# Will this change to a Trainium2 kernel pass its check?

The kernel runs 4 model parts in a row (aimv2, gmlpb, mamba370, rnnt) on the 8 cores of one Trainium2 chip. It is written with Tile and Bass and kept as a source tree under src/, which a build step joins into one file. The check builds it, runs it in the instruction-level simulator with the race detector on, and compares the outputs with a reference. The source before the change passes.

## The change

~~~diff
--- a/src/aimv2/dense.py
+++ b/src/aimv2/dense.py
@@ -1,6 +1,7 @@
 from src.aimv2.down import first_out, first_sums
 from src.aimv2.gate_up import gate_up
 from src.aimv2.project import norm, project
+from src.common import vectors
 from src.common.dims import ACT, GELU, LN_EXP, SILU
 from src.common.pe import warm
 from src.common.section import finished, section
@@ -12,7 +13,6 @@
 def dense(k):
     nc = k.nc
     with section(k, "aimv2_dense"):
-        k.act(nc.scalar.activation(k["hf"][:], k["hdt"][:, 1, :], ACT.Exp))
         added, c = project(k)
         k.pe.hold(nc.sync, c)
         rows = constants(k, k.io[0])
@@ -25,6 +25,8 @@
         for _ in range(2):
             copied = turn.copy(nc.scalar, k.act)
         def behind(g):
+            if g == 0:
+                vectors.turn(k, k.bank[6:8])
             if g in ISSUE:
                 k.stream.issue(ISSUE[g])
             if g == 1:
@@ -33,6 +35,7 @@
                 weights.fold(k, g - 2)
         ready = gate_up(k, ready, behind)
         nc.scalar.preload_act_table_set(LN_EXP)
+        k.act(nc.scalar.activation(k["hf"][:], k["hdt"][:, 1, :], ACT.Exp))
         copied[0].hold(nc.tensor, copied[1])
         k.dve.hold(nc.tensor, ready)
         first_sums(k, 0, k.bank[4])
--- a/src/common/exchange.py
+++ b/src/common/exchange.py
@@ -10,6 +10,7 @@
             sizes = {name: int(n) for name, n in (s.split("=") for s in sizes)}
             count = cc.remote_dma_broadcast_einops(out, src, remote_sem=sem, sizes=sizes or None, **{how: pattern})
             cc.wait_inc(sem, count, acquire=[out])
+        return cc.last_trigger
 def to_first(k, *sets):
     with k.tc.collective(replica_groups=CORES, shared_outs=[s[0] for s in sets], sems=len(sets), stream="outputs", alternate_barrier_sems=True) as cc:
         for arm in k.tc.SwitchCoreId([mybir.EngineType.Pool], n=128):
--- a/src/schedule.py
+++ b/src/schedule.py
@@ -1,9 +1,8 @@
 from src.aimv2 import loads as aimv2_loads
 from src.aimv2.attention import attention
 from src.aimv2.dense import dense
-from src.common import exchange, outputs, vectors
+from src.common import exchange, outputs
 from src.common.dims import AB, ABC
-from src.common.section import section
 from src.gmlpb import loads as gmlpb_loads
 from src.gmlpb.dense_out import dense_out
 from src.gmlpb.spatial import spatial
@@ -27,8 +26,6 @@
     attention(k)
     turn = "R e S t -> S e R t"
     exchange.send(k, (k["recv1a"][:], k["send1a"][:], turn), (k["recv1b"][:], k["send1b"][:], turn))
-    with section(k, "vectors"):
-        vectors.turn(k, k.bank[4:6])
     dense(k)
     exchange.send(k, (k["recv2"][:], k["gvn"][:].rearrange("p (s f) -> p s f", s=8), "R t S f -> S t R f"))
     spatial(k)
@@ -36,8 +33,9 @@
     dense_out(k)
     exchange.send(k, (k["recv4"][:], k["send4"][:], "R p q l -> S p R q l"))
     sequence(k)
-    exchange.send(k, (k["recv5"][:], k["send5"][:], "R p S f l -> S p R f l"))
-    y1, first = outputs.gather(k, ("y1_all", k["y1"][:]), ("y0_first", k["y0_0"][:]))
+    sent = exchange.send(k, (k["recv5"][:], k["send5"][:], "R p S f l -> S p R f l"))
+    with k.tc.issue_after(sent.ins):
+        y1, first = outputs.gather(k, ("y1_all", k["y1"][:]), ("y0_first", k["y0_0"][:]))
     last(k)
     rest, = outputs.gather(k, ("y0_rest", k["y0_1"][:]))
     outputs.store(k, outs[1], y1, ABC)
~~~

## Review

The change moves vectors.turn into dense's callback and delays the hf activation. It touches src/aimv2/dense.py first. What stands in the unchanged dense function, and which banks, waits and tiles does it use around the moved calls?

~~~text
$ cat -n src/aimv2/dense.py | sed -n '1,70p'
1	from src.aimv2.down import first_out, first_sums
2	from src.aimv2.gate_up import gate_up
3	from src.aimv2.project import norm, project
4	from src.common.dims import ACT, GELU, LN_EXP, SILU
5	from src.common.pe import warm
6	from src.common.section import finished, section
7	from src.gmlpb import dense_in
8	from src.gmlpb.loads import constants
9	from src.gmlpb.position import Turn
10	from src.mamba370 import weights
11	ISSUE = {1: "down01", 2: "win1", 3: "win0", 5: "wout1"}
12	def dense(k):
13	    nc = k.nc
14	    with section(k, "aimv2_dense"):
15	        k.act(nc.scalar.activation(k["hf"][:], k["hdt"][:, 1, :], ACT.Exp))
16	        added, c = project(k)
17	        k.pe.hold(nc.sync, c)
18	        rows = constants(k, k.io[0])
19	        k.stream.issue("wpg")
20	        k.stream.take(nc.vector)
21	        turn = Turn(k)
22	        turn.tiles(k.bank[4:6])
23	        ready = norm(k, added, c)
24	        nc.scalar.preload_act_table_set(SILU)
25	        for _ in range(2):
26	            copied = turn.copy(nc.scalar, k.act)
27	        def behind(g):
28	            if g in ISSUE:
29	                k.stream.issue(ISSUE[g])
30	            if g == 1:
31	                weights.halves(k)
32	            if 2 <= g <= 4:
33	                weights.fold(k, g - 2)
34	        ready = gate_up(k, ready, behind)
35	        nc.scalar.preload_act_table_set(LN_EXP)
36	        copied[0].hold(nc.tensor, copied[1])
37	        k.dve.hold(nc.tensor, ready)
38	        first_sums(k, 0, k.bank[4])
39	        ready = first_out(k, 0, k.bank[4])
40	        turn.tiles([k.bank[b] for b in (5, 7, 3, 6)])
41	        warm(k, k.bank[0], 4)
42	        ready = dense_in.norm_in(k, ready, [k.bank[4]])
43	        nc.scalar.preload_act_table_set(GELU)
44	        for engine, lane in ((nc.scalar, k.act), (nc.scalar, k.act), (nc.vector, k.dve), (nc.vector, k.dve)):
45	            copied = turn.copy(engine, lane)
46	        k.io[0].hold(nc.tensor, rows)
47	        k.io[0].hold(nc.vector, rows)
48	        done = dense_in.second_half(k, ready, k.bank[0:3])
49	        nc.scalar.preload_act_table_set(LN_EXP)
50	        c = dense_in.norm_second(k, done)
51	        ready = dense_in.rstd_second(k, c)
52	        send = dense_in.scale_second(k, ready)
53	        finished(k, "gvn", (k.dve, send))
54	        nc.scalar.preload_act_table_set(GELU)
55	        banks = [k.bank[b] for b in (3, 6, 7, 5)]
56	        copied[0].hold(nc.tensor, copied[1])
57	        k.act.hold(nc.tensor, done[0])
58	        counts = dense_in.first_half(k, banks)
59	        k.act.hold(nc.tensor, done[2])
60	        turn.tiles(k.bank[0:2])
61	        dense_in.gelu_first(k, counts, banks)
62	        for _ in range(2):
63	            turned = turn.copy(nc.vector, k.dve)
64	        last = warm(k, k.bank[4], 14)
65	        finished(k, ["wposT", "bank0", "bank1"], turned, (k.pe, last))
66	        finished(k, "bank2", (k.act, done[2]), (k.pe, last))
~~~

The change moves vectors.turn to another place and other banks. What does src/common/vectors.py read and write?

~~~text
$ cat -n src/common/vectors.py | sed -n '1,70p'
1	import concourse.bass as bass
2	from src.common.arena import CONST
3	from src.common.dims import BF16, F32
4	from src.common.pe import flip, flip_out
5	FIRST = {"gmlpb_g_a0": 0, "gmlpb_b_a0": 4, "mamba370_g_a": 8, "mamba370_g_o": 16, "taps": 32, "rnnt_g_m": 48, "rnnt_b_m": 52, "rnnt_b_mup": 56}
6	ROWS = 72
7	PLAN = {
8	    "rows": (CONST + 3488, [ROWS, 128], BF16),
9	    "cols": (CONST + 3744, [128, ROWS], F32),
10	    "urows": (CONST + 4032, [16, 96], BF16),
11	    "ucols": (CONST + 4224, [96, 16], F32),
12	    "skip": (CONST + 4288, [128, 2], BF16),
13	    "hdt": (CONST + 4320, [128, 2, 4], BF16),
14	    "hf": (CONST + 4352, [128, 4], F32),
15	    "h0": (CONST + 4384, [128, 128], BF16),
16	    "ghalf": (CONST + 4640, [128, 4], F32),
17	}
18	def column(k, name, n):
19	    return k["cols"][:, FIRST[name]:FIRST[name] + n]
20	def load(k, lane):
21	    nc, ins, rows = k.nc, k.ins, k["rows"]
22	    start, pid = nc.gpsimd.dma_start, nc.gpsimd.partition_id()
23	    for name, lo in FIRST.items():
24	        if name != "taps":
25	            src = ins[name].rearrange("(k p) -> k p", p=128)
26	            lane.dma(start(out=rows[lo:lo + src.shape[0], :], in_=src))
27	    taps, lo = ins["mamba370_taps"], FIRST["taps"]
28	    for f in range(2):
29	        lane.dma(start(out=rows[lo + 4 * f:lo + 4 * f + 4, :], in_=taps[:, bass.ds(pid * 256 + 128 * f, 128)]))
30	        lane.dma(start(out=rows[lo + 8 + 4 * f:lo + 12 + 4 * f, :], in_=taps[:, 2048 + 128 * f:2176 + 128 * f]))
31	    lane.dma(start(out=k["urows"][:], in_=ins["gmlpb_b_in0"][0:1536].rearrange("(u p) -> u p", p=96)))
32	    for h in range(4):
33	        out = k["skip"][64 * (h % 2):64 * (h % 2) + 64, h // 2:h // 2 + 1]
34	        lane.dma(start(out=out, in_=ins["mamba370_skip"][h:h + 1].partition_broadcast(64), allow_slow_non_contiguous=True))
35	    for i, n in enumerate(("dt_bias", "a_log")):
36	        lane.dma(start(out=k["hdt"][:, i, :], in_=ins[f"mamba370_{n}"].partition_broadcast(128)))
37	    for g in range(4):
38	        lane.dma(start(out=k["h0"][32 * g:32 * g + 6, :], in_=ins["rnnt_h0"][:, 128 * g:128 * g + 128]))
39	    return lane.n
40	def turn(k, banks):
41	    view, c = flip(k, banks[0], k["rows"], ROWS, 1)
42	    flip_out(k, k["cols"][:].unsqueeze(1), view, c)
43	    view, c = flip(k, banks[1], k["urows"], 16, 1, 96)
44	    flip_out(k, k["ucols"][:].unsqueeze(1), view, c)
~~~

vectors.turn flips rows and urows through banks[0] and banks[1] into cols and ucols, lines 40 to 44. What does section do on entry and at its end, since the change drops section "vectors"?

~~~text
$ cat -n src/common/section.py | sed -n '1,27p'
1	from contextlib import contextmanager
2	@contextmanager
3	def section(k, name):
4	    for lane in k.lanes:
5	        lane.restart()
6	    k.stream.restart()
7	    k.used, k.early, done = {}, {}, {}
8	    with k.tc.tile_critical(name=name, done=done):
9	        yield
10	        ends = [(lane, lane.n) for lane in k.lanes if lane.n and lane not in k.loose]
11	        for tensor_name, tensor in k.used.items():
12	            for lane, count in k.early.get(tensor_name, ends):
13	                done.setdefault((lane.sem, count), []).append(tensor[:])
14	        for lane in k.lanes:
15	            if lane.n:
16	                done.setdefault((lane.sem, lane.n), [])
17	    k.used = None
18	def finished(k, names, *at):
19	    for n in [names] if isinstance(names, str) else names:
20	        k.early[n] = at
21	def behind(k):
22	    t = k["scrap"]
23	    k.dve(k.nc.vector.memset(t[0:1, 0:1], 0.0))
24	    k.act(k.nc.scalar.copy(t[32:33, 0:1], k["eps"][32:33, :]))
25	    if k.pool.n:
26	        k.pool.hold(k.nc.gpsimd)
27	        k.pool(k.nc.gpsimd.memset(t[64:65, 0:1], 0.0))
~~~

vectors.turn calls flip and flip_out from src/common/pe.py. Which engines do they use, and which lanes do they hold and return?

~~~text
$ cat -n src/common/pe.py | sed -n '1,38p'
1	from src.common.dims import ALU, BF16
2	def flip(k, bank, src, n, tiles, width=128):
3	    step = 1024 // tiles
4	    ps = bank[:].bitcast(BF16).rearrange("p (t n) -> p t n", n=step)
5	    for t in range(tiles):
6	        last = k.nc.tensor.transpose(ps[0:width, t, 0:n], src[:, width * t:width * t + width], k["ident"][0:n, 0:n])
7	    return ps[0:width, :, 0:n], k.pe(last)
8	def flip_out(k, out, view, count, cols=None):
9	    k.pe.hold(k.nc.vector, count)
10	    if cols is None:
11	        return k.dve(k.nc.vector.tensor_copy(out, view))
12	    tiles = view.shape[1]
13	    for t in range(tiles):
14	        last = k.nc.vector.tensor_scalar(out[:, t, :], view[:, t, :], cols[:, t:t + 1], cols[:, tiles + t:tiles + t + 1], ALU.mult, ALU.add)
15	    return k.dve(last)
16	class Feed:
17	    def __init__(self, *pieces):
18	        self.queue = list(pieces)
19	    def add(self, *pieces):
20	        self.queue += pieces
21	    def take(self, n=1):
22	        for i in range(n):
23	            while self.queue:
24	                try:
25	                    next(self.queue[0])
26	                    break
27	                except StopIteration:
28	                    self.queue.pop(0)
29	            else:
30	                return i
31	        return n
32	    def drain(self):
33	        while self.take():
34	            pass
35	def warm(k, bank, n, columns=512):
36	    for _ in range(n):
37	        last = k.nc.tensor.matmul(bank[:, 0:columns], k["ones"][:], k["ones"][:, 0:1].to_broadcast([128, columns]), start=True, stop=True)
38	    return k.pe(last)
~~~

The callback behind(g) is passed to gate_up at line 34 of src/aimv2/dense.py. When is it called, and which banks does gate_up use at that time?

~~~text
$ cat -n src/aimv2/gate_up.py | sed -n '1,42p'
1	from src.aimv2.config import HID_GROUPS
2	from src.common.dims import ACT, ALU, OWN
3	from src.common.lanes import Ring
4	def _weight(k, which, f):
5	    if f < 20:
6	        name = f"{('gate', 'up')[which]}{f // 4}"
7	        return name, k[name][:, :, 128 * (f % 4):128 * (f % 4) + 128]
8	    return "gu5", k["gu5"][:, which, :, 128 * (f - 20):128 * (f - 20) + 128]
9	def gate_up(k, ready, behind):
10	    nc, pe, act, dve = k.nc, k.pe, k.act, k.dve
11	    h2T, hid = k["h2T"], k["hid"]
12	    banks = Ring([(k.bank[2 * i], k.bank[2 * i + 1]) for i in range(2)])
13	    dve.hold(nc.tensor, ready)
14	    read, sg_read = {}, {}
15	    for g, (f0, cnt) in enumerate(HID_GROUPS):
16	        pair = banks.take(nc.tensor)
17	        for which in range(2):
18	            for i in range(cnt):
19	                name, w = _weight(k, which, f0 + i)
20	                k.stream.ready(nc.tensor, name)
21	                for kt in range(8):
22	                    last = nc.tensor.matmul(pair[which][:, OWN * i:OWN * i + OWN], w[:, kt, :], h2T[:, kt, :], start=kt == 0, stop=kt == 7)
23	            c = pe(last)
24	            for i in range(cnt):
25	                f = f0 + i
26	                if f % 4 == 3 and f < 20 or f == 21:
27	                    name, _ = _weight(k, which, f)
28	                    if name != "gu5" or which:
29	                        k.stream.release(name, pe, c)
30	            read[which] = c
31	        sg = k[f"sg{g % 2}"]
32	        view = [p[:, 0:OWN * cnt].rearrange("p (i t) -> p i t", t=OWN) for p in pair]
33	        pe.hold(nc.scalar, read[0])
34	        if g >= 2:
35	            dve.hold(nc.scalar, sg_read[g - 2])
36	        c = act(nc.scalar.activation(sg[:, 0:cnt], view[0], ACT.Silu))
37	        act.hold(nc.vector, c)
38	        pe.hold(nc.vector, read[1])
39	        sg_read[g] = dve(nc.vector.tensor_tensor(hid[:, f0:f0 + cnt], sg[:, 0:cnt], view[1], ALU.mult))
40	        banks.give((act, c), (dve, sg_read[g]))
41	        behind(g)
42	    return dve.n
~~~

Section turns used tensors into end waits, and gate_up calls behind(0) after group 0 while its ring holds banks 0 to 3. Hazards to follow: cols read by weights without a wait, banks 6 and 7 before flip, hf read early. Which engines do weights.halves and weights.fold use, and what do they read?

~~~text
$ cat -n src/mamba370/weights.py | sed -n '1,23p'
1	from src.common.dims import ALU
2	from src.common.vectors import column
3	def halves(k):
4	    taps = column(k, "taps", 16)
5	    k.dve(k.nc.vector.tensor_scalar(taps, taps, 0.5, None, ALU.mult))
6	    k.dve(k.nc.vector.tensor_scalar(k["ghalf"][:], column(k, "mamba370_g_a", 8)[:, 4:8], 0.5, None, ALU.mult))
7	def fold(k, part):
8	    nc, dve, wf, cols = k.nc, k.dve, k["wf"], column(k, "mamba370_g_a", 8)
9	    name, src, n = ("wpg", k["wpg"], 260) if part == 2 else ("wzv", k["wzv"][:, part], 256)
10	    k.stream.ready(nc.vector, name)
11	    lo, g, half = 256 * part, k["ghalf"][:] if part == 0 else cols[:, 4:8], (0.5, ALU.mult) if part == 0 else (None,)
12	    for kt in range(4):
13	        last = nc.vector.tensor_scalar(wf[:, kt, lo:lo + n], src[:, kt, 0:n], cols[:, kt:kt + 1], half[0], ALU.mult, *half[1:])
14	    dve(last)
15	    dve.hold(nc.vector)
16	    for kt in range(4):
17	        last = nc.vector.scalar_tensor_tensor(wf[:, kt, lo:lo + n], src[:, kt + 4, 0:n], g[:, kt:kt + 1], wf[:, kt, lo:lo + n], ALU.mult, ALU.add)
18	    k.stream.release(name, dve, dve(last), last=part > 0)
19	def tap_diagonals(k):
20	    nc = k.nc
21	    for j in range(16):
22	        last = nc.vector.tensor_scalar(k["dtap"][:, j, :], k["ident"][:], column(k, "taps", 16)[:, j:j + 1], None, ALU.mult)
23	    k.dve(last)
~~~

Banks 6 and 7 are written by PE in behind(0). Which banks do project and norm use, and what makes PE wait for their readers?

~~~text
$ cat -n src/aimv2/project.py | sed -n '1,56p'
1	from src.common.dims import ABC, ACT, ALU, D
2	from src.common.pe import flip, flip_out
3	from src.common.norms import rstd
4	from src.common.section import finished
5	def project(k):
6	    nc, pe, dve = k.nc, k.pe, k.dve
7	    x0, x1 = k["x1_0"], k["x1_1"]
8	    out = []
9	    for n in range(2):
10	        for h in range(8):
11	            k.stream.ready(nc.tensor, f"wo{h // 4}")
12	            last = nc.tensor.matmul(k.bank[n][0:ABC, :], k["recv1a"][:, h, :], k[f"wo{h // 4}"][:, h % 4, 512 * n:512 * n + 512], start=h == 0, stop=h == 7)
13	        pe.hold(nc.vector, pe(last))
14	        cols = slice(512 * n, 512 * n + 512)
15	        out.append(dve(nc.vector.tensor_tensor(x0[:, cols], k.bank[n][0:ABC, :], k["xo_0"][:, cols], ALU.add)))
16	    for h in range(8):
17	        for n in range(2):
18	            last = nc.tensor.matmul(k.bank[2][D * n:D * n + D, :], k["recv1b"][:, h, :], k[f"wo{h // 4}"][:, h % 4, 512 * n:512 * n + 512], start=h == 0, stop=h == 7)
19	    c = pe(last)
20	    for j in range(2):
21	        k.stream.release(f"wo{j}", pe, c)
22	    return out, c
23	def norm(k, added, c):
24	    nc, pe, act, dve, st = k.nc, k.pe, k.act, k.dve, k["stats2"]
25	    x0, x1, h0, h1 = k["x1_0"], k["x1_1"], k["h2_0"], k["h2_1"]
26	    for n in range(2):
27	        dve.hold(nc.scalar, added[n])
28	        cols = slice(512 * n, 512 * n + 512)
29	        act(nc.scalar.activation(h0[:, cols], x0[:, cols], ACT.Square, scale=1 / 32, accum_out=st[0:ABC, n:n + 1]))
30	    act.hold(nc.vector)
31	    total = dve(nc.vector.tensor_tensor(st[0:ABC, 2:3], st[0:ABC, 0:1], st[0:ABC, 1:2], ALU.add))
32	    ready = rstd(k, st[0:ABC, 3:4], st[0:ABC, 2:3], [(dve, total)])
33	    pe.hold(nc.vector, c)
34	    added1 = dve(nc.vector.tensor_tensor(x1[:], k.bank[2][:], k["xo_1"][:], ALU.add))
35	    act.hold(nc.vector, ready)
36	    scaled = [dve(nc.vector.scalar_tensor_tensor(h0[:, 512 * n:512 * n + 512], x0[:, 512 * n:512 * n + 512], st[0:ABC, 3:4], k["gm_0"][:, 512 * n:512 * n + 512],
37	                                                 ALU.mult, ALU.mult)) for n in range(2)]
38	    dve.hold(nc.scalar, added1)
39	    dve_fold = act(nc.scalar.activation(h1[:], x1[:], ACT.Square, scale=1 / 32, accum_out=st[:, 4:5]))
40	    act.hold(nc.tensor, dve_fold)
41	    c = pe(nc.tensor.matmul(k.bank[3][:, 0:1], k["fold"][:], st[:, 4:5], start=True, stop=True))
42	    ready = rstd(k, st[:, 5:6], k.bank[3][:, 0:1], [(pe, c)])
43	    h2T = k["h2T"]
44	    for n in range(2):
45	        dve.hold(nc.tensor, scaled[n])
46	        view, c = flip(k, k.bank[6 + n], h0[:, 512 * n:512 * n + 512], ABC, 4)
47	        last = flip_out(k, h2T[:, 4 * n:4 * n + 4, 0:ABC], view, c)
48	    act.hold(nc.vector, ready)
49	    c = dve(nc.vector.scalar_tensor_tensor(h1[:], x1[:], st[:, 5:6], k["gm_1"][:], ALU.mult, ALU.mult))
50	    dve.hold(nc.tensor, c)
51	    finished(k, ["xo_0", "xo_1", "gm_0", "gm_1"], (dve, c))
52	    view, c = flip(k, k.bank[0], h1[:], 128, 4)
53	    pe.hold(nc.vector, c)
54	    for n in range(2):
55	        last = nc.vector.tensor_copy(h2T[:, 4 * n:4 * n + 4, ABC:ABC + D], view[:, :, D * n:D * n + D])
56	    return dve(last)
~~~

The change moves the writes of hf, cols and ucols. Where in src/ are hf, hdt, cols, ucols, column, rows, urows and vectors used?

~~~text
$ grep -rnE '"hf"|"hdt"|"cols"|"ucols"|column\(|"rows"|"urows"|vectors|"ident"|loose' src
src/main.py:6:from src.common.vectors import PLAN as VECTORS
src/aimv2/dense.py:15:        k.act(nc.scalar.activation(k["hf"][:], k["hdt"][:, 1, :], ACT.Exp))
src/aimv2/attention.py:7:from src.common import consts, vectors
src/aimv2/attention.py:74:        rows = vectors.load(k, vector_lane)
src/aimv2/attention.py:91:        finished(k, list(vectors.PLAN), (vector_lane, rows))
src/aimv2/scores.py:30:            last = nc.vector.tensor_scalar(k["diag"][:, t, :], k["ident"][:], k["nm"][:, t0 + t:t0 + t + 1], None, ALU.mult)
src/aimv2/attend.py:55:            last = nc.tensor.transpose(ps[:, 128 * t:128 * t + 128], k["mixn"][:, t, :], k["ident"][:])
src/schedule.py:4:from src.common import exchange, outputs, vectors
src/schedule.py:30:    with section(k, "vectors"):
src/schedule.py:31:        vectors.turn(k, k.bank[4:6])
src/common/section.py:10:        ends = [(lane, lane.n) for lane in k.lanes if lane.n and lane not in k.loose]
src/common/kit.py:25:        self.loose = set(self.io)
src/common/stream.py:12:        k.loose |= set(self.lane)
src/common/consts.py:4:    "ident": (CONST, [128, 128], BF16),
src/common/consts.py:34:    return _diagonals(k, "ident", 1.0)
src/common/vectors.py:8:    "rows": (CONST + 3488, [ROWS, 128], BF16),
src/common/vectors.py:9:    "cols": (CONST + 3744, [128, ROWS], F32),
src/common/vectors.py:10:    "urows": (CONST + 4032, [16, 96], BF16),
src/common/vectors.py:11:    "ucols": (CONST + 4224, [96, 16], F32),
src/common/vectors.py:13:    "hdt": (CONST + 4320, [128, 2, 4], BF16),
src/common/vectors.py:14:    "hf": (CONST + 4352, [128, 4], F32),
src/common/vectors.py:18:def column(k, name, n):
src/common/vectors.py:19:    return k["cols"][:, FIRST[name]:FIRST[name] + n]
src/common/vectors.py:21:    nc, ins, rows = k.nc, k.ins, k["rows"]
src/common/vectors.py:31:    lane.dma(start(out=k["urows"][:], in_=ins["gmlpb_b_in0"][0:1536].rearrange("(u p) -> u p", p=96)))
src/common/vectors.py:36:        lane.dma(start(out=k["hdt"][:, i, :], in_=ins[f"mamba370_{n}"].partition_broadcast(128)))
src/common/vectors.py:41:    view, c = flip(k, banks[0], k["rows"], ROWS, 1)
src/common/vectors.py:42:    flip_out(k, k["cols"][:].unsqueeze(1), view, c)
src/common/vectors.py:43:    view, c = flip(k, banks[1], k["urows"], 16, 1, 96)
src/common/vectors.py:44:    flip_out(k, k["ucols"][:].unsqueeze(1), view, c)
src/common/pe.py:6:        last = k.nc.tensor.transpose(ps[0:width, t, 0:n], src[:, width * t:width * t + width], k["ident"][0:n, 0:n])
src/gmlpb/dense_in.py:4:from src.common.vectors import column
src/gmlpb/dense_in.py:20:    return flip_out(k, k["ghT"][:], view, c, column(k, "gmlpb_g_a0", 8))
src/gmlpb/dense_in.py:75:            last = k.nc.scalar.activation(k["uT"][:, u0 + i, :], banks[g][0:ABC, TILE * i:TILE * i + TILE], ACT.Gelu_apprx_tanh, bias=k["ucols"][:, u0 + i:u0 + i + 1])
src/gmlpb/position.py:21:                last = k.nc.tensor.transpose(ps[:, c], k[f"wpp{t}"][:, c, :], k["ident"][0:ABC, 0:ABC])
src/mamba370/link.py:9:            last = nc.tensor.transpose(ps[:, 256 * r + 128 * f:256 * r + 128 * f + 128], k["u"][:, f, 128 * r:128 * r + 128], k["ident"][:])
src/mamba370/steps.py:12:    c = dve(nc.vector.tensor_tensor(xb[:], bank[:, 0:16].rearrange("p (r h) -> p r h", r=4), wide(k["hdt"][:, 0, :]), ALU.add))
src/mamba370/steps.py:24:    return dve(nc.vector.scalar_tensor_tensor(da[:], dt[:], -1.0, wide(k["hf"][:]), ALU.mult, ALU.mult))
src/mamba370/steps.py:44:        last = nc.tensor.transpose(rows[0:12, 128 * r:128 * r + 128], parts[:, r, :], k["ident"][:])
src/mamba370/own.py:5:from src.common.vectors import column
(52 lines in all)
~~~

halves and fold run on nc.vector and read cols, the tensor flip_out now writes on the same engine; halves has no dve.hold before that read. Which pages speak of same-engine order in the race detector?

~~~text
$ grep -rnE '[Ss]ame[- ]engine|own engine|[Ii]n[- ]order|program order|race detect' docs
(library or docs, not printed)
~~~

The grep in docs pointed to 02-vector-engine.md lines 325 to 354 on same-engine reads and held instructions. Is cols' copy ordered before the tensor_scalar of halves without a semaphore?

~~~text
$ cat -n docs/trainium-docs/engines/02-vector-engine.md | sed -n '318,372p'
(library or docs, not printed)
~~~

Line 325 of the page leaves it to the author of raw bass code to write the semaphore for a same-engine data dependency. The callbacks' halves still lacks a dve wait for cols, and fold(0) reads cols before its hold at line 15. How does src/mamba370/steps.py order consecutive vector reads of just-written tiles, and where is hf read?

~~~text
$ cat -n src/mamba370/steps.py | sed -n '1,47p'
1	from src.common.dims import ACT, ALU, BF16
2	from src.mamba370.config import DT, T
3	def wide(t):
4	    return t.unsqueeze(1).to_broadcast([128, 4, 4])
5	def step_sizes(k, bank):
6	    nc, pe, act, dve = k.nc, k.pe, k.act, k.dve
7	    xb, ab = k["xb"], k["ab"]
8	    for r in range(4):
9	        for kt in range(4):
10	            last = nc.tensor.matmul(bank[:, 4 * r:4 * r + 4], k["mhT"][:, kt, 128 * r:128 * r + 128], k["wf"][:, kt, DT:DT + 4], start=kt == 0, stop=kt == 3)
11	    pe.hold(nc.vector, pe(last))
12	    c = dve(nc.vector.tensor_tensor(xb[:], bank[:, 0:16].rearrange("p (r h) -> p r h", r=4), wide(k["hdt"][:, 0, :]), ALU.add))
13	    dve.hold(nc.scalar, c)
14	    for func, extra in ((ACT.Abs, {}), (ACT.Exp, {"scale": -1.0}), (ACT.Ln, {"bias": 1.0})):
15	        act.hold(nc.scalar)
16	        c = act(nc.scalar.activation(ab[:], (xb if func is ACT.Abs else ab)[:], func, **extra))
17	    return c
18	def softplus(k, ready):
19	    nc, dve = k.nc, k.dve
20	    xb, ab, da, dt = k["xb"], k["ab"], k["da"], k["dtc"]
21	    k.act.hold(nc.vector, ready)
22	    dve(nc.vector.scalar_tensor_tensor(dt[:], xb[:], 0.0, ab[:], ALU.max, ALU.add))
23	    dve.hold(nc.vector)
24	    return dve(nc.vector.scalar_tensor_tensor(da[:], dt[:], -1.0, wide(k["hf"][:]), ALU.mult, ALU.mult))
25	def running_sum(k, ready, bank, row_bank):
26	    nc, pe, act, dve = k.nc, k.pe, k.act, k.dve
27	    da, runp, parts = k["da"][:].rearrange("p r h -> p (r h)"), k["runp"], k["parts"]
28	    dve.hold(nc.tensor, ready)
29	    nc.tensor.matmul(bank[:, 16:32], k["causalf"][:], da, start=True, stop=False, skip_group_check=True)
30	    for r in (3, 2, 1):
31	        last = nc.tensor.matmul(bank[:, 32 - 4 * r:32], k["onef"][:].to_broadcast([128, 128]), da[:, 0:4 * r], start=False, stop=r == 1, skip_group_check=True)
32	    pe.hold(nc.vector, pe(last))
33	    total = bank[:, 16:32].rearrange("p (r h) -> p r h", r=4)
34	    dve(nc.vector.tensor_copy(parts[:, :, 0:4], total))
35	    dve.hold(nc.vector)
36	    dve(nc.vector.tensor_tensor(runp[:], total, parts[:, :, 0:4], ALU.subtract))
37	    dve.hold(nc.vector)
38	    dve(nc.vector.tensor_copy(parts[:, :, 4:8], runp[:]))
39	    dve.hold(nc.vector)
40	    c = dve(nc.vector.tensor_tensor(parts[:, :, 8:12], runp[:], parts[:, :, 4:8], ALU.subtract))
41	    dve.hold(nc.tensor, c)
42	    rows = row_bank[:].bitcast(BF16)
43	    for r in range(4):
44	        last = nc.tensor.transpose(rows[0:12, 128 * r:128 * r + 128], parts[:, r, :], k["ident"][:])
45	    pe.hold(nc.scalar, pe(last))
46	    copied = act(nc.scalar.copy(k["run3"][:], rows[0:12, 0:T]))
47	    return copied, dve(nc.vector.tensor_scalar(k["runc"][:], total, -1.0, None, ALU.mult))
~~~

src/mamba370/steps.py waits with dve.hold(nc.vector) before a vector read of a fresh vector output at lines 23, 35, 37 and 39, and reads hf at line 24, in a later stage. The detector's code for same-engine pairs was not seen. Does the check report the pair of vectors.turn's cols copy and the cols reads of halves?

## Verdict

1. The change moves vectors.turn into behind(0) of gate_up on banks 6 and 7, moves the hf Exp behind gate_up, and queues the gather behind the last send.
2. Banks 6 and 7: norm's flips (project.py 46) are read by vector copies. gate_up line 13 holds PE for norm's last vector count; gate_up uses banks 0 to 3. The next turn.tiles on 7 and 6 follows k.dve.hold(nc.tensor, ready), dense.py 37, with dve.n. This hazard is closed.
3. hf: the listed reader is steps.py 24, in a later stage; section.py 10 to 16 gives the end counts. This hazard is closed as far as read.
4. cols: section "vectors" ended before dense, so Tile ordered cols before its readers. Now flip_out copies cols on nc.vector in behind(0), and halves reads taps and mamba370_g_a from cols on nc.vector in behind(1). Between them nc.vector waits for PE and for ACT; the ACT wait at g 1 rests on PE, since lines 34 and 35 hold dve from g 2, for sg_read[0], counted before the copy. No dve.hold(nc.vector) stands there. fold(0) also reads cols before its hold at line 15.
5. The vector page, line 325, leaves the semaphore for a same-engine data dependency to the author of raw bass code. This weighs most: the detector likely reports a data race.

Forecast: data race.

## The check

~~~text
tile_stack_aimv2_gmlpb_mamba370_rnnt.py: 50 modules, 1948 lines
E   concourse.bass_interp.WorkerRaceCondition: Worker process crashed during simulation: 1 (exit code 1), 2 (exit code 1), 3 (exit code 1), 4 (exit code 1), 5 (exit code 1), 6 (exit code 1), 7 (exit code 1), 8 (exit code 1)
E   Worker 1 raised bass_rust.RaceCondition: Single-core race (core 0)
E   READ(timed_kernel/cols_1417) without proper synchronization with prior op WRITE(timed_kernel/cols_1417) which is DVE instruction #102, but this READ is only synchronized with DVE instructions through #100.
E   Prior Instruction I-1419 : DVE TensorCopy wait:S[pe]>=108 out=[dt.float32@timed_kernel/cols_1417_set:[[72, 128], [1, 72]]] in=[dt.bfloat16@bank6_set:[[1024, 128], [1, 72]]]  update:S[dve]++1 layer=timed_kernel
E   Current Instruction I-1484 : DVE TensorScalarPtr out=[dt.float32@timed_kernel/cols_1417_set+32:[[72, 128], [1, 16]]] in=[dt.float32@timed_kernel/cols_1417_set+32:[[72, 128], [1, 16]], 0.5] op0=AluOpType.mult reverse0=False op1=AluOpType.bypass reverse1=False apply_transpose=False is_tensor_scalar_addr=False is_scalar_tensor_tensor=False is_tensor_tensor_scan=False negate_second_output=False  update:S[dve]++1 layer=timed_kernel
E   Prior WRITE AP: PhysicalAccessPattern(ap=[[72, 128], [1, 72]], offset=0, dtype=dt.float32, dynamic_ap_info=None, memref='timed_kernel/cols_1417', memsetref='timed_kernel/cols_1417_set', shape_register=None, bass_ap=None)
E   Current READ AP: PhysicalAccessPattern(ap=[[72, 128], [1, 16]], offset=32, dtype=dt.float32, dynamic_ap_info=None, memref='timed_kernel/cols_1417', memsetref='timed_kernel/cols_1417_set', shape_register=None, bass_ap=None)
E   Shadow view of prior WRITE:798
E   Shadow view of current READ:858
E   Prior Instruction Traceback:
E     File "test_sim_stack_aimv2_gmlpb_mamba370_rnnt.py", line 1161, in test_tile_stack_aimv2_gmlpb_mamba370_rnnt
E       _rtest()
E     File "test_sim_stack_aimv2_gmlpb_mamba370_rnnt.py", line 867, in test_tile_stack_aimv2_gmlpb_mamba370_rnnt
E       _ret = tile_stack_aimv2_gmlpb_mamba370_rnnt_kernel(tc, ins, outs)
E     File "src/main.py:26, in tile_stack_aimv2_gmlpb_mamba370_rnnt_kernel
E       schedule__run(k)
E     File "src/schedule.py:29, in schedule__run
E       aimv2_dense__dense(k)
E     File "src/aimv2/dense.py:36, in aimv2_dense__dense
E       ready = aimv2_gate_up__gate_up(k, ready, behind)
E     File "src/aimv2/gate_up.py:41, in aimv2_gate_up__gate_up
E       behind(g)
E     File "src/aimv2/dense.py:29, in behind
E       common_vectors__turn(k, k.bank[6:8])
E     File "src/common/vectors.py:42, in common_vectors__turn
E       common_pe__flip_out(k, k["cols"][:].unsqueeze(1), view, c)
E     File "src/common/pe.py:11, in common_pe__flip_out
E       return k.dve(k.nc.vector.tensor_copy(out, view))
E   Current Instruction Traceback:
E     File "test_sim_stack_aimv2_gmlpb_mamba370_rnnt.py", line 1161, in test_tile_stack_aimv2_gmlpb_mamba370_rnnt
E       _rtest()
E     File "test_sim_stack_aimv2_gmlpb_mamba370_rnnt.py", line 867, in test_tile_stack_aimv2_gmlpb_mamba370_rnnt
E       _ret = tile_stack_aimv2_gmlpb_mamba370_rnnt_kernel(tc, ins, outs)
E     File "src/main.py:26, in tile_stack_aimv2_gmlpb_mamba370_rnnt_kernel
E       schedule__run(k)
E     File "src/schedule.py:29, in schedule__run
E       aimv2_dense__dense(k)
E     File "src/aimv2/dense.py:36, in aimv2_dense__dense
E       ready = aimv2_gate_up__gate_up(k, ready, behind)
E     File "src/aimv2/gate_up.py:41, in aimv2_gate_up__gate_up
...
E     File "src/mamba370/weights.py:5, in mamba370_weights__halves
E       k.dve(k.nc.vector.tensor_scalar(taps, taps, 0.5, None, common_dims__ALU.mult))
E   caused by RuntimeError: in instruction I-1484: OpDebugInfo(OpDebugInfoData { op_name: None, tensorizer_id: None, filename: Some("tile_stack_aimv2_gmlpb_mamba370_rnnt.py"), lineno: Some(1085), bass_funcname: Some("mamba370_weights__halves"), kernel_name: Some("test_tile_stack_aimv2_gmlpb_mamba370_rnnt:timed_kernel"), 
E   (The other workers' errors are in this exception's `raised`, and on stderr.)
1 failed
~~~

## Finding the cause

The check answers yes: it reports the DVE write of cols at vectors.py line 42 and the unordered DVE read at weights.py line 5. The cure may be a dve.hold(nc.vector) in halves. Where in src/ are halves, fold and vectors.turn called?

~~~text
$ grep -rnE 'halves\(|\.fold\(|vectors\.turn|tap_diagonals\(|column\(' src
src/aimv2/dense.py:29:                vectors.turn(k, k.bank[6:8])
src/aimv2/dense.py:33:                weights.halves(k)
src/aimv2/dense.py:35:                weights.fold(k, g - 2)
src/schedule.py:46:    outputs.store_halves(k, outs[3], outputs.gather_halves(k, k["y3"]))
src/common/outputs.py:16:def gather_halves(k, y3):
src/common/outputs.py:21:def store_halves(k, out, halves):
src/common/vectors.py:18:def column(k, name, n):
src/gmlpb/dense_in.py:20:    return flip_out(k, k["ghT"][:], view, c, column(k, "gmlpb_g_a0", 8))
src/gmlpb/dense_out.py:30:        tap_diagonals(k)
src/mamba370/own.py:17:    nc, m, g = k.nc, k["recv5"][:].rearrange("p c f l -> p (c f) l"), column(k, "mamba370_g_o", 16)
src/mamba370/weights.py:3:def halves(k):
src/mamba370/weights.py:4:    taps = column(k, "taps", 16)
src/mamba370/weights.py:6:    k.dve(k.nc.vector.tensor_scalar(k["ghalf"][:], column(k, "mamba370_g_a", 8)[:, 4:8], 0.5, None, ALU.mult))
src/mamba370/weights.py:8:    nc, dve, wf, cols = k.nc, k.dve, k["wf"], column(k, "mamba370_g_a", 8)
src/mamba370/weights.py:19:def tap_diagonals(k):
src/mamba370/weights.py:22:        last = nc.vector.tensor_scalar(k["dtap"][:, j, :], k["ident"][:], column(k, "taps", 16)[:, j:j + 1], None, ALU.mult)
src/rnnt/mlp.py:52:    g, b = column(k, "rnnt_g_m", 4), column(k, "rnnt_b_m", 4)
src/rnnt/mlp.py:58:    nc, pe, act, dve, bias = k.nc, k.pe, k.act, k.dve, column(k, "rnnt_b_mup", 16)
~~~

The gather under issue_after stayed open in the review, as the run stopped in the race before it was settled. Where is _queue_behind defined in lib/concourse?

~~~text
$ grep -rnE 'def _queue_behind|_queue_behind\(' lib/concourse
(library or docs, not printed)
~~~

In dense, first_sums and first_out are called after the moved Exp that writes hf. Do src/aimv2/down.py lines 1 to 28 add waits that cover ucols for the scalar engine later?

~~~text
$ cat -n src/aimv2/down.py | sed -n '1,28p'
1	from src.common.dims import ABC, ALU, D
2	from src.common.section import finished
3	TILES = 22
4	def first_sums(k, n, bank, lo=0, hi=TILES, last_use=False):
5	    nc = k.nc
6	    for f in range(lo, hi):
7	        k.stream.ready(nc.tensor, f"down{n}{f // 8}")
8	        last = nc.tensor.matmul(bank[0:ABC, :], k["hid"][:, f, 0:ABC], k[f"down{n}{f // 8}"][:, f % 8, :], start=f == 0, stop=f == TILES - 1)
9	    return k.pe(last)
10	def first_out(k, n, bank):
11	    k.pe.hold(k.nc.vector)
12	    cols = slice(512 * n, 512 * n + 512)
13	    c = k.dve(k.nc.vector.tensor_tensor(k["y0_0"][:, cols], bank[0:ABC, :], k["x1_0"][:, cols], ALU.add))
14	    finished(k, "y0_0", (k.dve, c))
15	    return c
16	def rest_sums(k, bank):
17	    nc = k.nc
18	    for f in range(TILES):
19	        for n in range(2):
20	            k.stream.ready(nc.tensor, f"down{n}{f // 8}")
21	            last = nc.tensor.matmul(bank[D * n:D * n + D, :], k["hid"][:, f, ABC:ABC + D], k[f"down{n}{f // 8}"][:, f % 8, :], start=f == 0, stop=f == TILES - 1)
22	    c = k.pe(last)
23	    for n in range(2):
24	        for j in range(3):
25	            k.stream.release(f"down{n}{j}", k.pe, c)
26	def rest_out(k, bank):
27	    k.pe.hold(k.nc.vector)
28	    finished(k, "y0_1", (k.dve, k.dve(k.nc.vector.tensor_tensor(k["y0_1"][:], bank[:], k["x1_1"][:], ALU.add))))
~~~

rstd and row_stats in src/common/norms.py stand between gate_up and the readers of ucols and cols in src/gmlpb/dense_in.py. Which engine waits do they add?

~~~text
$ cat -n src/common/norms.py | sed -n '1,17p'
1	from src.common.dims import ACT
2	def rstd(k, out, var, ready=()):
3	    nc, act = k.nc, k.act
4	    for lane, count in ready:
5	        lane.hold(nc.scalar, count)
6	    act(nc.scalar.activation(out, var, ACT.Ln, bias=k["eps"][0:out.shape[0], :]))
7	    act.hold(nc.scalar)
8	    return act(nc.scalar.activation(out, out, ACT.Exp, scale=-0.5))
9	def row_stats(k, st, x, n, parts, ready=()):
10	    nc, dve = k.nc, k.dve
11	    for lane, count in ready:
12	        lane.hold(nc.vector, count)
13	    for i in range(parts):
14	        dve(nc.vector.bn_stats(st[0:n, 8 + 6 * i:14 + 6 * i], x[0:n, 512 * i:512 * i + 512]))
15	    dve.hold(nc.vector)
16	    c = dve(nc.vector.bn_aggr(st[0:n, 0:2], st[0:n, 8:8 + 6 * parts]))
17	    return rstd(k, st[0:n, 2:3], st[0:n, 1:2], [(dve, c)])
~~~

norms.py lines 11 to 17 add dve holds for vector and scalar, so ucols is likely covered in gelu_first. The grep pointed to lib/concourse/tile.py line 1809 for _queue_behind. Which instructions of the gather does it put behind the send?

~~~text
$ cat -n lib/concourse/tile.py | sed -n '1805,1850p'
(library or docs, not printed)
~~~

Lines 1817 to 1826 of lib/concourse/tile.py go through the instructions traced after the block's start and give each one on the send's engine, unless its name is in _collective_ready_signals, a NoSync dependency on the send. The patch adds a dve hold in weights.halves, called at dense.py line 33. Does the check pass with it?

The check names a single-core race on cols: the DVE TensorCopy of vectors.py line 42 is DVE instruction 102, and the DVE TensorScalarPtr of weights.py line 5 is synchronized with DVE instructions only through 100. Before the change, section "vectors" wrote cols, so Tile ordered the dense section's accesses to cols behind that write. The change calls vectors.turn in behind(0) at dense.py line 29, inside section "aimv2_dense", the section that also holds the reader. behind(1) then calls halves, which reads taps and mamba370_g_a from cols on nc.vector. gate_up puts only PE and ACT waits before it for nc.vector, and neither follows the copy's dve increment. A dve.hold(nc.vector) at the head of halves waits for the copy; fold runs later on nc.vector, behind the same wait.

~~~diff
--- a/src/mamba370/weights.py
+++ b/src/mamba370/weights.py
@@ -2,6 +2,7 @@
 from src.common.vectors import column
 def halves(k):
     taps = column(k, "taps", 16)
+    k.dve.hold(k.nc.vector)
     k.dve(k.nc.vector.tensor_scalar(taps, taps, 0.5, None, ALU.mult))
     k.dve(k.nc.vector.tensor_scalar(k["ghalf"][:], column(k, "mamba370_g_a", 8)[:, 4:8], 0.5, None, ALU.mult))
 def fold(k, part):
~~~

The race on cols between vectors.py line 42 and weights.py line 5 should be gone, since nc.vector waits for the dve count that follows both copies. The kernel likely passes; the queued gather in schedule.py remains the less certain part, as no run has gone past the race yet.

~~~text
tile_stack_aimv2_gmlpb_mamba370_rnnt.py: 50 modules, 1949 lines
Relative error of output 0 in the simulator: 3.386e-03
Relative error of output 1 in the simulator: 5.304e-03
Relative error of output 2 in the simulator: 7.124e-03
Relative error of output 3 in the simulator: 8.391e-03
1 passed
~~~

## Why

In the changed kernel, behind(0) in src/aimv2/dense.py calls vectors.turn inside section "aimv2_dense", and its nc.vector copy (src/common/vectors.py line 42) writes cols. behind(1) then calls halves, whose nc.vector tensor_scalar at src/mamba370/weights.py line 5 reads cols. The check raised RaceCondition: the write is DVE instruction 102, while the read is synchronized with DVE instructions only through 100. With a dve hold on nc.vector added in halves and the rest of the change kept, the check passed, which bears out the missing wait on semaphore dve.

In these runs, the copy into cols and the later read by halves of columns it wrote, both on nc.vector, failed in one section with no wait covering the copy and held with a dve wait between them; in the source before the change, which passed, the copy stood in an earlier section.

Read before the verdict: src/aimv2/dense.py:1-70, src/common/vectors.py:1-70, src/common/section.py:1-27, src/common/pe.py:1-38, src/aimv2/gate_up.py:1-42, src/mamba370/weights.py:1-23, src/aimv2/project.py:1-56, docs/trainium-docs/engines/02-vector-engine.md:318-372, src/mamba370/steps.py:1-47.
